# Will this change to a Trainium2 kernel pass its check?

The kernel runs 4 model parts in a row (lintf, samvit, mingru, tinystar) on the 8 cores of one Trainium2 chip. It is written with Tile and Bass and kept as a source tree under src/, which a build step joins into one file. The check builds it, runs it in the instruction-level simulator with the race detector on, and compares the outputs with a reference. The source before the change passes.

## The change

~~~diff
--- a/src/lintf/second.py
+++ b/src/lintf/second.py
@@ -2,15 +2,18 @@
 from src.common.kit import OP, P
 from src.lintf import plan
 from src.lintf.config import EPS, HT, KT, N, WIDTH
-def output(k, s, half, mixed):
+def projected(k, s, half, mixed=None):
     b = plan.REST[half]
-    x, mix, x2, x2b = k.t["lin_x"], k.t["lin_mix"], k.t["lin_x2"], k.t["lin_x2b"]
+    x, mix = k.t["lin_x"], k.t["lin_mix"]
     residual = lambda m: (x[:, m * P : (m + 1) * P], k.t["ident"][:, half * N : half * N + N])
     w = mm.column_blocks([k.w["lin_wo"]], KT)
     out, m = project.project(k, s, b["out"], w, lambda kt: mix[:, kt, :], KT, KT, N, "lintf_b_o", residual, ready=lambda kt: [mixed])
     mm.idle(k, s, half, b["norm"][0])
-    xb, xf = project.split_sum(k, s, "lin", out, b["out"], [m])
-    s.holds(x, mix, x2, x2b, k.t["ident"], k.t["vec_lintf"], k.slot_of["lin_wo"])
+    s.holds(x, mix, k.t["ident"], k.t["vec_lintf"], k.slot_of["lin_wo"], k.banks[b["out"]])
+    return out, m
+def output(k, s, half, out, m):
+    xb, xf = project.split_sum(k, s, "lin", out, plan.REST[half]["out"], [m])
+    s.holds(k.t["lin_x2"], k.t["lin_x2b"])
     return xf, xb
 def normed(k, s, half, xf, xb):
     b, x2, x2b = plan.REST[half], k.t["lin_x2"], k.t["lin_x2b"]
@@ -18,14 +21,6 @@
     ready = norm.feature_norm(k, s, "lin", x2[:], x2b[:], k.t["lin_hn"], range(KT), WIDTH, EPS, "lintf_g_m", "lintf_b_m", b["norm"], (xf, xb), idle)
     s.holds(x2, x2b, *(k.t["lin_" + n] for n in ("sq", "c", "t", "rstd", "hn")), k.t["ones"], k.t[EPS], k.t["cols_lintf"])
     return ready
-def norm_piece(k, s, half, first):
-    b, x2, n = plan.REST[half], k.t["lin_x2"], "lin"
-    if first:
-        norm.squares(k, s, n, x2[:], k.t["lin_x2b"][:], range(KT), WIDTH, "lintf_b_m", b["norm"], (None, None))
-        s.holds(x2, k.t["lin_x2b"], k.t["lin_sq"], k.t["lin_c"], k.t["ones"], k.banks[b["norm"][1]])
-    else:
-        norm.normalize(k, s, n, x2[:], k.t["lin_hn"], range(KT), WIDTH, EPS, "lintf_g_m", "lintf_b_m", b["norm"])
-        s.holds(*(k.t["lin_" + n] for n in ("c", "t", "rstd", "hn")), k.t[EPS], k.t["cols_lintf"])
 def up(k, s, ring, ready=(None,) * KT):
     h, hid = k.t["lin_hn"], k.t["lin_hid"]
     w = mm.column_blocks([k.w["lin_up0"], k.w["lin_up1"]], 8)
--- a/src/mingru/plan.py
+++ b/src/mingru/plan.py
@@ -32,4 +32,5 @@
 F, U, Y = 4, 5, 6
 OUT, NORM = 7, (None, 0)
 GATE, UP, DOWN, ROWS, IDLE = 1, 2, 3, 4, 5
+TURN = (4, 5, 6, 7)
 
--- a/src/mingru/second.py
+++ b/src/mingru/second.py
@@ -3,29 +3,39 @@
 from src.common.kit import ACT, OP, P
 from src.mingru import plan
 from src.mingru.config import CT, EPS, HT, KT, N, WIDTH
-def attend(k, s):
+def attend(k, s, turner):
     z, own, x2, x2b = (k.t["min_" + n] for n in ("z", "own", "x2", "x2b"))
     residual = lambda m: (k.t["ident"][:], own[:, m, :])
     w = lambda kt, m: k.w["min_wo"][:, kt, m * P : (m + 1) * P]
     out, m = project.project(k, s, plan.OUT, w, lambda kt: z[:, kt, :], CT, KT, N, "mingru_b_o", residual, late=True)
+    turner.turn(2)
     xb, xf = project.split_sum(k, s, "min", out, plan.OUT, [m])
-    idle = (4, 5, plan.IDLE)
-    norm.feature_norm(k, s, "min", x2[:], x2b[:], k.t["min_hm"], range(KT), WIDTH, EPS, "mingru_g_m", None, plan.NORM, (xf, xb), idle)
+    marks = norm.squares(k, s, "min", x2[:], x2b[:], range(KT), WIDTH, None, plan.NORM, (xf, xb), (0, 0, 0))
+    turner.turn(1)
+    ready = norm.normalize(k, s, "min", x2[:], k.t["min_hm"], range(KT), WIDTH, EPS, "mingru_g_m", None, plan.NORM, marks)
     tables.use(k, "silu")
     s.holds(z, own, x2, x2b, *(k.t["min_" + n] for n in ("sq", "t", "rstd", "hm")), k.slot_of["min_wo"])
     s.holds(*(k.t[n] for n in ("ident", "ones", EPS, "vec_mingru", "cols_mingru")))
-def mlp(k, s):
+    return xf, ready
+def mlp(k, s, xf, ready, turner):
     h, act, hid, x2, y = (k.t["min_" + n] for n in ("hm", "act", "hid", "x2", "y"))
     outs, marks = [bank(k, b, [P, HT, N]) for b in (plan.GATE, plan.UP)], []
     for out, name in zip(outs, ("gate", "up")):
         w = mm.column_blocks([k.w[f"min_{name}{i}"] for i in range(3)], KT)
-        marks.append(mm.chain(s.pe, ((out[:, m, :], w(kt, m), h[:, kt, :]) for m in range(HT) for kt in range(KT))))
+        marks.append(mm.chain(s.pe, ((out[:, m, :], w(kt, m), h[:, kt, :]) for m in range(HT) for kt in range(KT)), after=ready[:1]))
+    turner.copy(s.dve.tensor_copy)
+    turner.copy(s.act.copy)
+    turner.copy(s.dve.tensor_copy)
+    turner.turn(3)
     m = s.act.activation(act[:], outs[0], ACT.Silu, after=[marks[0]], last=[k.banks[plan.GATE]])
     m = s.dve.tensor_tensor(hid[:], outs[1], act[:], OP.mult, after=[marks[1], m], last=[k.banks[plan.UP]])
+    turner.copy(s.act.copy)
+    turner.copy(s.act.copy)
+    turner.copy(s.dve.tensor_copy)
     out = bank(k, plan.DOWN, [P, KT, N])
     w = mm.row_blocks([k.w["min_down0"], k.w["min_down1"]], 8)
     m = mm.chain(s.pe, mm.features(lambda m: out[:, m, :], w, lambda kt: hid[:, kt, :], range(HT), range(KT)), after=[m])
-    m = s.dve.tensor_tensor(y[:], out, x2[:], OP.add, after=[m], last=[k.banks[plan.DOWN]])
+    m = s.dve.tensor_tensor(y[:], out, x2[:], OP.add, after=[xf, m], last=[k.banks[plan.DOWN]])
     s.holds(h, act, hid, x2, y, *(k.slot_of[f"min_{n}"] for n in ("gate0", "gate1", "gate2", "down0", "down1")))
     return m
 
--- a/src/mingru/stats.py
+++ b/src/mingru/stats.py
@@ -6,10 +6,11 @@
 def half_bias(k, s, cols):
     s.dve.tensor_scalar(k.t["min_halfb"][:], vectors.column(k, "mingru_b_f"), 1.5, 0.5, OP.add, OP.mult, after=[cols])
     s.holds(k.t["min_halfb"], k.t["cols_mingru"])
-def normed(k, s, m):
+def normed(k, s, m, between):
     x, sq, rs, sh, xg = k.t["sam_y"][:, 0:KT, :], k.t["min_ssq"], k.t["min_srs"], k.t["min_sh"], k.t["min_sxg"]
     g = s.dve.tensor_tensor(xg[:], x, vectors.spread(k, "mingru_g_a", 0, KT, 64), OP.mult, after=[m])
     m = s.act.activation(sq[:], x, ACT.Square, after=[m])
+    between()
     var = bank(k, plan.STATS, [P, 64])
     m = mm.chain(s.pe, ((var, k.t["ones"][:], sq[:, kt, :]) for kt in range(KT)), after=[m])
     m = norm.inverse_root(k, s, rs[:], var, 1.0 / WIDTH, EPS, [m], last=[k.banks[plan.STATS]])
--- a/src/schedule.py
+++ b/src/schedule.py
@@ -27,7 +27,7 @@
 from src.tinystar import second as tin_second
 SLOTS = 16
 FLAT = "p a b -> p (a b)"
-ORDER = [*range(16), 6, 7, 8, 9, 1, 11, 12, 13, 14, 0, 2]
+ORDER = [*range(16), 6, 7, 8, 9, 1, 11, 12, 13, 14, 2, 3]
 PLANS = (consts.PLAN, vectors.PLAN, lin_plan.TENSORS, sam_plan.TENSORS, min_plan.TENSORS, tin_plan.TENSORS)
 def run(tc, ins, outs):
     with ExitStack() as es:
@@ -65,7 +65,7 @@
         vectors.columns(k, s, "lintf", 2)
     k.filler = sam_bias.filler(k)
     with section(k, "lin_attend1") as s:
-        x2 = lin_second.output(k, s, 1, mix.mixed(k, s, 1, mix.state(k, s)))
+        x2 = lin_second.output(k, s, 1, *lin_second.projected(k, s, 1, mix.mixed(k, s, 1, mix.state(k, s))))
         ready = lin_second.normed(k, s, 1, *x2)
         tables.use(k, "gelu")
         ring = Ring(*lin_plan.REST[1]["ring"])
@@ -77,12 +77,9 @@
 def first_half_mixed(k):
     with section(k, "lin_mixed0") as s:
         mix.mixed(k, s, 0)
-def first_half_output(k):
-    with section(k, "lin_output0") as s:
-        lin_second.output(k, s, 0, None)
-def first_half_norm(k, first):
+def first_half_norm(k):
     with section(k, "lin_norm0") as s:
-        lin_second.norm_piece(k, s, 0, first)
+        lin_second.normed(k, s, 0, None, None)
 def first_half_mlp(k):
     with section(k, "lin_mlp0") as s:
         ring = Ring(*lin_plan.REST[0]["ring"])
@@ -124,8 +121,6 @@
     take(1, "flag_sums")
     with section(k, "sam_own") as s:
         sam_second.own(k, s)
-    first_half_output(k)
-    first_half_norm(k, True)
     tables.use(k, "ln_exp")
 def mingru(k, take):
     with section(k, "sam_finish") as s:
@@ -133,19 +128,18 @@
     exchange.all_gather(k, "x", k.t["min_x"][:], k.t["sam_y"][:, 0:4, :].rearrange(FLAT), "R p c -> S p R c")
     with section(k, "min_stats") as s:
         s.raises(k.t["flag_normed"], s.dve)
-        stats.normed(k, s, None)
+        between = []
+        stats.normed(k, s, None, lambda: between.extend(lin_second.projected(k, s, 0)))
     exchange.all_gather(k, "normed", k.t["min_h"][:], k.t["min_sh"][:].rearrange(FLAT), "R p c -> S p R c")
     take(2, "flag_normed", pause=1.5)
-    first_half_norm(k, False)
+    with section(k, "lin_output0") as s:
+        lin_second.output(k, s, 0, between[0], None)
+    first_half_norm(k)
     tables.use(k, "silu")
-    with section(k, "tin_pair_keys") as s:
-        tin_keys.pair_keys(k, s)
-    with section(k, "tin_turn") as s:
-        tin_keys.turn(k, s, range(6))
     with section(k, "tin_cols") as s:
         vectors.columns(k, s, "tinystar", 4)
     with section(k, "sam_rows") as s:
-        rows.to_rows(k, s, k.t["sam_y"], k.t["sam_rows"][:], sam_plan.ROWS, copy=s.dve.tensor_copy)
+        rows.to_rows(k, s, k.t["sam_y"], k.t["sam_rows"][:], sam_plan.ROWS)
         s.holds(k.t["sam_y"], k.t["sam_rows"], k.t["ident"])
     with section(k, "min_gates") as s:
         s.raises(k.t["flag_z"], s.dve)
@@ -155,6 +149,8 @@
     take(6, "flag_z")
     with section(k, "min_own") as s:
         own.run(k, s)
+    with section(k, "tin_pair_keys") as s:
+        tin_keys.pair_keys(k, s)
     first_half_mlp(k)
     outputs.send(k, "y1")
     outputs.send(k, "y0", 0)
@@ -162,10 +158,9 @@
     take(2)
     outputs.store(k, "y1")
     outputs.store(k, "y0")
-    with section(k, "min_attend") as s:
-        min_second.attend(k, s)
-    with section(k, "min_mlp") as s:
-        min_second.mlp(k, s)
+    with section(k, "min_last") as s:
+        turner = tin_keys.Turner(k, s, min_plan.TURN)
+        min_second.mlp(k, s, *min_second.attend(k, s, turner), turner)
     tables.use(k, "ln_exp")
 def tinystar(k, take):
     with section(k, "tin_attention") as s:
--- a/src/tinystar/attention.py
+++ b/src/tinystar/attention.py
@@ -25,14 +25,14 @@
     out, m = scores(k, s, 0, queries)
     a = s.dve.tensor_reduce(m1[:], out.rearrange("p j c -> p c j"), X, OP.max, after=[m])
     out, m = scores(k, s, 1, ())
-    b = s.dve.tensor_reduce(m2[:], out.rearrange("p j c -> p c j"), X, OP.max, after=[m])
+    b = s.act.copy(m2[:], out, after=[m])
     out, m = scores(k, s, 2, [new_key])
-    mm.idle(k, s, 7, plan.OUT)
-    m = s.dve.tensor_tensor(m1[:], m1[:], m2[:], OP.max, after=[a, b, m])
-    m = s.dve.tensor_tensor(m3[:], m1[:], out[:, 0, :], OP.max, after=[m])
+    m = s.dve.tensor_tensor(m1[:], m1[:], out[:, 0, :], OP.max, after=[a, m])
+    a = s.dve.tensor_tensor(m3[:], m2[:, 0, :], m2[:, 1, :], OP.max, after=[b])
+    a = s.dve.tensor_tensor(m3[:], m3[:], m2[:, 2, :], OP.max, after=[a])
+    m = s.dve.tensor_tensor(m3[:], m3[:], m1[:], OP.max, after=[a, m])
     tp = bank(k, plan.MAX, [72, 2, P], BF)
     m = mm.transposes(s.pe, ((tp[:, i, :], m3[:, i * 72 : i * 72 + 72]) for i in range(2)), k.t["ident"][:], after=[m])
-    mm.idle(k, s, 3, plan.OUT)
     m = s.dve.tensor_reduce(mx[:], tp, X, OP.max, negate=True, after=[m])
     diagonal = k.t["ident"][0:72, 0:72].unsqueeze(1).broadcast_to([72, 2, 72])
     m = s.dve.tensor_tensor(d[:], diagonal, mx[:].unsqueeze(2).broadcast_to([72, 2, 72]), OP.mult, after=[m])
@@ -56,7 +56,7 @@
     sums = lambda out: [[(out, k.t["ones"][:], p[:, j, :], [ready[j]]) for j in range(7)]]
     md = softmax.inverse_sums(k, s, plan.DEN, [P, 144], sums, rinv[:], any_size=True)
     m = mm.chain(s.pe, mms + [(out, vn[:], p[:, 6, :], [new_value])], after=[paired])
-    mm.idle(k, s, 4, plan.OUT)
+    mm.idle(k, s, 2, plan.OUT)
     cut = lambda t, a, u: t[a * 64 : a * 64 + 64, :].rearrange("p (c a t u) -> p a u t c", c=PAIRS, a=2, u=2)[:, a, u]
     mine = lambda a: mix[a * 64 : a * 64 + 64].rearrange("p t (c a) -> p a t c", a=2)
     after, marks = [m, md], []
--- a/src/tinystar/keys.py
+++ b/src/tinystar/keys.py
@@ -27,18 +27,22 @@
     tail = pair_up(k, s, "tin_k", k.slot_of["lin_wk"])
     for a in (0, 64):
         s.dve.tensor_copy(tail[:, :, a : a + 64], k.w["tin_k_tail"])
-def turn(k, s, pairs):
-    main, tail, kt, tt = k.w["tin_k2"], k.w["tin_k2_tail"], k.t["tin_kt"], k.t["tin_tt"]
-    ring = Ring(*plan.TURN)
-    for c in pairs:
-        b, credit = ring.take()
-        ps = bank(k, b, [P, 6, P], BF)
-        tiles = [(ps[:, j, :], main[:, c, j].rearrange("p a e -> p (a e)")) for j in range(MAIN)] + [(ps[:, MAIN, :], tail[:, c, :])]
-        m = mm.transposes(s.pe, tiles, k.t["ident"][:], after=credit)
-        copy = (s.dve.tensor_copy, s.act.copy)[c % 3 == 1]
-        copy(kt[:, c], ps[:, 0:MAIN], after=[m])
-        ring.free(b, copy(tt[:, c], ps[:, MAIN]))
-    s.holds(kt, tt, k.t["ident"], k.slot_of["lin_wk"], *(k.banks[b] for b in plan.TURN))
+class Turner:
+    def __init__(self, k, s, banks):
+        self.k, self.s, self.ring, self.next, self.turned = k, s, Ring(*banks), 0, []
+        s.holds(k.t["tin_kt"], k.t["tin_tt"], k.t["ident"], k.slot_of["lin_wk"], *(k.banks[b] for b in banks))
+    def turn(self, n):
+        k, main, tail = self.k, self.k.w["tin_k2"], self.k.w["tin_k2_tail"]
+        for c in range(self.next, self.next + n):
+            b, credit = self.ring.take()
+            ps = bank(k, b, [P, 6, P], BF)
+            tiles = [(ps[:, j, :], main[:, c, j].rearrange("p a e -> p (a e)")) for j in range(MAIN)] + [(ps[:, MAIN, :], tail[:, c, :])]
+            self.turned.append((c, b, ps, mm.transposes(self.s.pe, tiles, k.t["ident"][:], after=credit)))
+        self.next += n
+    def copy(self, copy):
+        c, b, ps, m = self.turned.pop(0)
+        copy(self.k.t["tin_kt"][:, c], ps[:, 0:MAIN], after=[m])
+        self.ring.free(b, copy(self.k.t["tin_tt"][:, c], ps[:, MAIN]))
 def pair_values(k, s):
     tail = pair_up(k, s, "tin_v", k.slot_of["tin_k"])
     m = s.dve.memset(tail, 0.0)
--- a/src/tinystar/plan.py
+++ b/src/tinystar/plan.py
@@ -13,7 +13,7 @@
     ("odd", "tin_h", [P, 6, 12], BF),
     ("odd", "tin_qs", [P, 6, 12], BF),
     ("odd", "tin_m1", [P, 144], F32),
-    ("odd", "tin_m2", [P, 144], F32),
+    ("odd", "tin_m2", [P, 3, 144], BF),
     ("odd", "tin_m3", [P, 144], BF),
     ("odd", "tin_m", [72, 2], F32),
     ("odd", "tin_d", [72, 2, 72], BF),
@@ -35,7 +35,6 @@
     ("odd", "tin_y", [P, 6, 12], BF),
     ("recv", "tin_rows", [96, 768], BF),
 ]
-TURN = (1, 2)
 NORM_A = (0, 1)
 Q, SWAP, KN, VN = 2, 3, 4, 0
 S, MAX = (5, 6, 7), 1
~~~

## Review

The diff edits ORDER, the first_half functions and the order of the sections in src/schedule.py, and moves tin_pair_keys behind min_own. The question for src/schedule.py lines 1 to 80 is what ORDER indexes.

~~~text
$ cat -n src/schedule.py | sed -n '1,80p'
1	from contextlib import ExitStack
2	from src import outputs, setup
3	from src.common import arena, consts, exchange, mm, rows, tables, vectors
4	from src.common.kit import Kit
5	from src.common.ring import Ring
6	from src.common.section import section
7	from src.common.stream import Stream
8	from src.lintf import loads as lin_loads
9	from src.lintf import mix, norm_in, query, state
10	from src.lintf import plan as lin_plan
11	from src.lintf import second as lin_second
12	from src.mingru import gates, own, stats
13	from src.mingru import loads as min_loads
14	from src.mingru import plan as min_plan
15	from src.mingru import second as min_second
16	from src.samvit import attention as sam_attention
17	from src.samvit import bias as sam_bias
18	from src.samvit import loads as sam_loads
19	from src.samvit import plan as sam_plan
20	from src.samvit import project_in
21	from src.samvit import second as sam_second
22	from src.tinystar import attention as tin_attention
23	from src.tinystar import keys as tin_keys
24	from src.tinystar import loads as tin_loads
25	from src.tinystar import plan as tin_plan
26	from src.tinystar import queries
27	from src.tinystar import second as tin_second
28	SLOTS = 16
29	FLAT = "p a b -> p (a b)"
30	ORDER = [*range(16), 6, 7, 8, 9, 1, 11, 12, 13, 14, 0, 2]
31	PLANS = (consts.PLAN, vectors.PLAN, lin_plan.TENSORS, sam_plan.TENSORS, min_plan.TENSORS, tin_plan.TENSORS)
32	def run(tc, ins, outs):
33	    with ExitStack() as es:
34	        k = Kit(tc, ins, outs)
35	        es.enter_context(arena.placed(k, PLANS, SLOTS, min_plan.APART))
36	        k.gathers = outputs.gathers(k)
37	        es.enter_context(exchange.opened(k, k.gathers))
38	        es.enter_context(tc.manual_schedule())
39	        groups = [*lin_loads.loads(ins), *sam_loads.loads(ins), *min_loads.loads(ins), *tin_loads.loads(ins)]
40	        groups[15:15] = [tin_loads.past(ins, "k")]
41	        groups[24:24] = [tin_loads.past(ins, "v")]
42	        take = Stream(k, groups, ORDER).take
43	        setup.first(k, take)
44	        lintf(k, take)
45	        samvit(k, take)
46	        mingru(k, take)
47	        tinystar(k, take)
48	def warm(k, n, b):
49	    with section(k, "warm") as s:
50	        mm.idle(k, s, n, b)
51	def lintf(k, take):
52	    with section(k, "lin_in") as s:
53	        s.raises(k.t["flag_state"], s.act, s.dve)
54	        state.run(k, s, norm_in.run(k, s, norm_in.stats(k, s)))
55	    exchange.all_gather(k, "state", k.t["lin_parts"][:], k.t["lin_part"][:].rearrange(FLAT), "R p c -> S p R c")
56	    take(7, "flag_state", pause=1.5)
57	    with section(k, "lin_q") as s:
58	        query.run(k, s)
59	    with section(k, "sam_bias_in") as s:
60	        sam_bias.prepare(k, s)
61	    vectors.load(k, "samvit", k.pool)
62	    vectors.load(k, "mingru", k.pool)
63	    setup.zeros(k)
64	    with section(k, "cols_lintf") as s:
65	        vectors.columns(k, s, "lintf", 2)
66	    k.filler = sam_bias.filler(k)
67	    with section(k, "lin_attend1") as s:
68	        x2 = lin_second.output(k, s, 1, mix.mixed(k, s, 1, mix.state(k, s)))
69	        ready = lin_second.normed(k, s, 1, *x2)
70	        tables.use(k, "gelu")
71	        ring = Ring(*lin_plan.REST[1]["ring"])
72	        sam_bias.collect(k, s, ring)
73	        lin_second.down(k, s, ring, 1, x2[0], lin_second.up(k, s, ring, ready))
74	    tables.use(k, "ln_exp")
75	    with section(k, "cols_samvit") as s:
76	        vectors.columns(k, s, "samvit", 3)
77	def first_half_mixed(k):
78	    with section(k, "lin_mixed0") as s:
79	        mix.mixed(k, s, 0)
80	def first_half_output(k):
~~~

ORDER lists slots, and Stream receives groups with the past keys inserted at index 15 and past values at 24; lines 1 to 80 did not show Stream itself. Following first_half_output and the mingru hunks, the question for lines 80 to 159 is which sections and takes stand in the old order.

~~~text
$ cat -n src/schedule.py | sed -n '80,159p'
80	def first_half_output(k):
81	    with section(k, "lin_output0") as s:
82	        lin_second.output(k, s, 0, None)
83	def first_half_norm(k, first):
84	    with section(k, "lin_norm0") as s:
85	        lin_second.norm_piece(k, s, 0, first)
86	def first_half_mlp(k):
87	    with section(k, "lin_mlp0") as s:
88	        ring = Ring(*lin_plan.REST[0]["ring"])
89	        marks = lin_second.up(k, s, ring)
90	        tables.use(k, "ln_exp")
91	        m = lin_second.down(k, s, ring, 0, None, marks)
92	        rows.to_rows(k, s, k.t["lin_y0"], k.t["lin_rows0"][:], lin_plan.REST[0]["rows"], [m])
93	        s.holds(k.t["lin_rows0"])
94	def samvit(k, take):
95	    with section(k, "sam_norm") as s:
96	        project_in.normed(k, s)
97	    with section(k, "sam_k") as s:
98	        s.raises(k.t["flag_k"], s.act)
99	        project_in.keys(k, s)
100	    exchange.pair_swap(k, "k", [(k.t["sam_k"][:, 1], k.t["sam_k"][:, 0])])
101	    take(7, "flag_k")
102	    with section(k, "sam_v") as s:
103	        project_in.values(k, s)
104	    exchange.pair_swap(k, "v", [(k.t["sam_v"][64:128, :], k.t["sam_v"][0:64, :])])
105	    with section(k, "sam_q") as s:
106	        project_in.queries(k, s)
107	        rows.to_rows(k, s, k.t["lin_y1"], k.t["lin_rows1"][:], lin_plan.REST[1]["rows"])
108	        s.holds(k.t["lin_rows1"], k.t["lin_y1"])
109	    outputs.send(k, "y0", 1)
110	    vectors.load(k, "tinystar", k.pool)
111	    first_half_mixed(k)
112	    with section(k, "sam_attention") as s:
113	        sam_second.attend(k, s, sam_attention.run(k, s))
114	    exchange.pair_swap(k, "hidden_in", [(k.t["sam_hp"][:], k.t["sam_ho"][:])])
115	    tables.use(k, "gelu")
116	    with section(k, "sam_up_own") as s:
117	        sam_second.up(k, s, "o")
118	    with section(k, "min_cols") as s:
119	        stats.half_bias(k, s, vectors.columns(k, s, "mingru", 0))
120	    with section(k, "sam_sums") as s:
121	        s.raises(k.t["flag_sums"], s.act)
122	        sam_second.sums(k, s)
123	    exchange.pair_swap(k, "sums", [(k.t["sam_recv"][:], k.t["sam_send"][:])])
124	    take(1, "flag_sums")
125	    with section(k, "sam_own") as s:
126	        sam_second.own(k, s)
127	    first_half_output(k)
128	    first_half_norm(k, True)
129	    tables.use(k, "ln_exp")
130	def mingru(k, take):
131	    with section(k, "sam_finish") as s:
132	        sam_second.finish(k, s, 4)
133	    exchange.all_gather(k, "x", k.t["min_x"][:], k.t["sam_y"][:, 0:4, :].rearrange(FLAT), "R p c -> S p R c")
134	    with section(k, "min_stats") as s:
135	        s.raises(k.t["flag_normed"], s.dve)
136	        stats.normed(k, s, None)
137	    exchange.all_gather(k, "normed", k.t["min_h"][:], k.t["min_sh"][:].rearrange(FLAT), "R p c -> S p R c")
138	    take(2, "flag_normed", pause=1.5)
139	    first_half_norm(k, False)
140	    tables.use(k, "silu")
141	    with section(k, "tin_pair_keys") as s:
142	        tin_keys.pair_keys(k, s)
143	    with section(k, "tin_turn") as s:
144	        tin_keys.turn(k, s, range(6))
145	    with section(k, "tin_cols") as s:
146	        vectors.columns(k, s, "tinystar", 4)
147	    with section(k, "sam_rows") as s:
148	        rows.to_rows(k, s, k.t["sam_y"], k.t["sam_rows"][:], sam_plan.ROWS, copy=s.dve.tensor_copy)
149	        s.holds(k.t["sam_y"], k.t["sam_rows"], k.t["ident"])
150	    with section(k, "min_gates") as s:
151	        s.raises(k.t["flag_z"], s.dve)
152	        gates.run(k, s)
153	    tables.use(k, "gelu")
154	    exchange.all_to_all(k, "z", k.t["min_z"][:], k.t["min_zs"][:].rearrange(FLAT), "R p (S c) -> S p R c")
155	    take(6, "flag_z")
156	    with section(k, "min_own") as s:
157	        own.run(k, s)
158	    first_half_mlp(k)
159	    outputs.send(k, "y1")
~~~

Lines 80 to 159 showed takes of 7, 1, 2 and 6, after the take of 7 at line 56, tin_pair_keys in front of take(6), and outputs sent after first_half_mlp. The Stream class named at line 42 and the new ring of keys need their definitions; the question is where Stream, section, Ring, holds, raises and slot_of are written.

~~~text
$ grep -rnE 'class |def section|def holds|def raises|slot_of|take\(|def (placed|past|loads|turn|bank|idle|late|split_sum|squares|normalize|feature_norm|to_rows)\b' src
src/tinystar/queries.py:24:    s.holds(h, qs, q, k.t["swap"], k.t["ident"], k.t["vec_tinystar"], k.slot_of["tin_wq"], k.banks[plan.SWAP])
src/tinystar/queries.py:34:    s.holds(kn, vn, k.slot_of["tin_wkk"])
src/tinystar/attention.py:71:    s.holds(vn, rinv, mix, tmp, p, k.t["ones"], k.t["swap"], k.slot_of["tin_k"], *(k.banks[b] for b in (plan.MIX, plan.ACROSS)))
src/tinystar/loads.py:6:def past(ins, c):
src/tinystar/loads.py:9:def loads(ins):
src/tinystar/keys.py:24:    s.holds(slot, k.slot_of[name])
src/tinystar/keys.py:27:    tail = pair_up(k, s, "tin_k", k.slot_of["lin_wk"])
src/tinystar/keys.py:30:def turn(k, s, pairs):
src/tinystar/keys.py:34:        b, credit = ring.take()
src/tinystar/keys.py:41:    s.holds(kt, tt, k.t["ident"], k.slot_of["lin_wk"], *(k.banks[b] for b in plan.TURN))
src/tinystar/keys.py:43:    tail = pair_up(k, s, "tin_v", k.slot_of["tin_k"])
src/tinystar/second.py:14:    s.holds(y, mix, x2, x2b, hn, *(k.t["tin_" + n] for n in ("sq", "c", "t", "rstd")), k.slot_of["tin_wo"])
src/tinystar/second.py:25:    s.holds(k.t["tin_hh"], hid, part, k.t["ident"], k.t["vec_tinystar"], k.slot_of["tin_up0"])
src/samvit/project_in.py:14:    s.holds(h, k.t["ident"], k.t["vec_samvit"], k.slot_of["sam_wk"])
src/samvit/project_in.py:23:    s.holds(h, k.t["ident"], k.t["vec_samvit"], k.slot_of["sam_wv"])
src/samvit/project_in.py:29:    s.holds(h, q, k.t["ident"], k.t["vec_samvit"], k.slot_of["sam_wq"], k.banks[plan.Q])
src/samvit/loads.py:2:def loads(ins):
src/samvit/second.py:14:    s.holds(y, mix, x2, x2b, h, *(k.t["sam_" + n] for n in ("sq", "c", "t", "rstd")), k.slot_of["sam_wo"])
src/samvit/second.py:20:    s.holds(h, hid, k.t["ident"], k.t["vec_samvit"], k.slot_of["sam_up0"], k.slot_of["sam_up1"])
src/samvit/second.py:25:    s.holds(k.t["sam_hid" + who], k.slot_of["sam_down0"], k.slot_of["sam_down1"])
src/schedule.py:56:    take(7, "flag_state", pause=1.5)
src/schedule.py:101:    take(7, "flag_k")
src/schedule.py:124:    take(1, "flag_sums")
src/schedule.py:138:    take(2, "flag_normed", pause=1.5)
src/schedule.py:155:    take(6, "flag_z")
src/schedule.py:162:    take(2)
src/common/mm.py:9:class Filler:
src/common/mm.py:21:def idle(k, s, n, b, after=()):
src/common/norm.py:16:def squares(k, s, tag, x, xb, kts, width, shift, banks, after, idle=(0, 0, 0)):
src/common/norm.py:31:def normalize(k, s, tag, x, h, kts, width, eps, gain, shift, banks, after=(None, None)):
src/common/norm.py:44:def feature_norm(k, s, tag, x, xb, h, kts, width, eps, gain, shift, banks, after, idle=(0, 0, 0)):
src/common/section.py:3:class Lane:
src/common/section.py:24:class Section:
src/common/section.py:29:    def holds(self, *tensors):
src/common/section.py:31:    def raises(self, flag, *lanes):
src/common/section.py:42:def section(k, name):
src/common/kit.py:8:class Kit:
src/common/kit.py:13:        self.t, self.banks, self.w, self.slot_of, self.filler = {}, [], {}, {}, None
src/common/arena.py:36:def placed(k, plans, slots, apart=()):
src/common/arena.py:48:def bank(k, i, shape, dtype=F32, base=0):
(63 lines in all)
~~~

The grep showed line 27 of src/tinystar/keys.py handing the slot of lin_wk to pair_up for tin_k, and left Stream out of the first forty lines. The question in src/common/stream.py, the module imported at schedule.py line 7, is which slot each group gets.

~~~text
$ cat -n src/common/stream.py | sed -n '1,60p'
1	from math import prod
2	from src.common.arena import SLOT
3	from src.common.kit import P
4	RUN = 1024
5	SEMS = 4
6	PATTERNS = {1: ("p (a) -> p a",), 2: ("p (a b) -> p a b",), 3: ("p (a b c) -> p a b c",)}
7	def whole(src, *shape):
8	    return [(lambda v: v, src)], shape
9	def strips(run, src, *shape):
10	    n = shape[-1]
11	    return [(lambda v, c=c: v[:, :, c : min(c + run, n)], src[:, :, c : min(c + run, n)]) for c in range(0, n, run)], shape
12	def cols(w, lo=0, hi=None, run=RUN):
13	    hi = w.shape[1] if hi is None else hi
14	    return strips(run, w[:, lo:hi].rearrange("(k p) n -> p k n", p=P), w.shape[0] // P, hi - lo)
15	def rows(w, lo, hi, run=RUN):
16	    return strips(run, w[lo * P : hi * P, :].rearrange("(k p) n -> p k n", p=P), hi - lo, w.shape[1])
17	def side_by_side(*ws):
18	    kk, n = ws[0].shape
19	    pieces = [(lambda v, i=i: v[:, :, i, :], w[:, :].rearrange("(k p) n -> p k n", p=P)) for i, w in enumerate(ws)]
20	    return pieces, (kk // P, len(ws), n)
21	class Stream:
22	    def __init__(self, k, groups, order):
23	        self.k, self.groups, self.order, self.next = k, list(groups), order, 0
24	        self.sems = [k.tc.alloc_semaphore(f"load{i}") for i in range(SEMS)]
25	        self.gates = k.tc.alloc_semaphore("gate")
26	    def load(self):
27	        k, i, group, sem = self.k, self.order[self.next], self.groups[self.next], self.sems[self.next % SEMS]
28	        slot, at, n, done = k.slots[i], 0, 0, {}
29	        with k.tc.tile_critical(name=f"load{self.next}", done=done):
30	            for name, (pieces, shape) in group:
31	                size = prod(shape)
32	                view = slot[:, at : at + size].rearrange(*PATTERNS[len(shape)], **dict(zip("abc", shape)))
33	                for select, src in pieces:
34	                    k.sp.dma_start(out=select(view), in_=src).then_inc(sem, 16)
35	                    n += 16
36	                k.w[name], k.slot_of[name] = view, slot
37	                at += size
38	            assert at <= SLOT, group
39	            done[(sem, n)] = [slot[:]]
40	        self.next += 1
41	    def gate(self, names, sent=False, pause=0):
42	        k, ts = self.k, [self.k.t[name][:] for name in names]
43	        with k.tc.tile_critical(name=f"gate{self.next}", done={(self.gates, 1): ts}):
44	            (k.sp.clobber_nop if sent else k.sp.keepalive_nop)([k.sp.lower_ap(t) for t in ts])
45	            if pause:
46	                k.sp.nop(cycle_cnt=int(pause * 1200))
47	            k.sp.nop().then_inc(self.gates, 1)
48	    def take(self, n, *names, sent=False, pause=0):
49	        if names:
50	            self.gate(names, sent, pause)
51	        for _ in range(n):
52	            self.load()
~~~

The same grep result shows pair_up and the slots in src/tinystar/keys.py, which the diff rewrites. The question for lines 1 to 60 is which bytes pair_keys reads and writes.

~~~text
$ cat -n src/tinystar/keys.py | sed -n '1,60p'
1	from src.common import mm
2	from src.common.arena import bank
3	from src.common.kit import BF, OP, P
4	from src.common.ring import Ring
5	from src.tinystar import plan
6	from src.tinystar.config import FAR, MAIN, PAIRS
7	def masks(k, s):
8	    m = k.t["tin_masks"]
9	    view = m[:].rearrange("p i (c a h) -> p i c a h", c=PAIRS, a=2)
10	    z = s.pool.memset(m[:], 0.0)
11	    s.pool.memset(view[0:64, 0, :, 1, :], FAR, after=[z])
12	    s.pool.memset(view[64:128, 0, :, 0, :], FAR)
13	    by_seq = m[:, 1].rearrange("p (b h) -> p b h", h=12)
14	    s.pool.affine_select(by_seq, by_seq, [[-1, 12], [0, 12]], OP.is_equal, FAR, base=0, channel_multiplier=1)
15	    for name in ("q", "kn", "vn"):
16	        s.pool.memset(k.t["tin_" + name][:], 0.0)
17	    s.holds(m, *(k.t["tin_" + n] for n in ("q", "kn", "vn")))
18	def pair_up(k, s, name, slot):
19	    main = k.w[name].rearrange("p (c a) (j e) -> p c a j e", a=2, e=64)
20	    dst = slot[:, 0:3840].rearrange("p (c j a e) -> p c j a e", c=PAIRS, j=MAIN, a=2)
21	    for a in range(2):
22	        s.dve.tensor_copy(dst[:, :, :, a, :], main[:, :, a])
23	    k.w[name + "2"], k.w[name + "2_tail"] = dst, slot[:, 3840:4608].rearrange("p (c e) -> p c e", c=PAIRS)
24	    s.holds(slot, k.slot_of[name])
25	    return k.w[name + "2_tail"]
26	def pair_keys(k, s):
27	    tail = pair_up(k, s, "tin_k", k.slot_of["lin_wk"])
28	    for a in (0, 64):
29	        s.dve.tensor_copy(tail[:, :, a : a + 64], k.w["tin_k_tail"])
30	def turn(k, s, pairs):
31	    main, tail, kt, tt = k.w["tin_k2"], k.w["tin_k2_tail"], k.t["tin_kt"], k.t["tin_tt"]
32	    ring = Ring(*plan.TURN)
33	    for c in pairs:
34	        b, credit = ring.take()
35	        ps = bank(k, b, [P, 6, P], BF)
36	        tiles = [(ps[:, j, :], main[:, c, j].rearrange("p a e -> p (a e)")) for j in range(MAIN)] + [(ps[:, MAIN, :], tail[:, c, :])]
37	        m = mm.transposes(s.pe, tiles, k.t["ident"][:], after=credit)
38	        copy = (s.dve.tensor_copy, s.act.copy)[c % 3 == 1]
39	        copy(kt[:, c], ps[:, 0:MAIN], after=[m])
40	        ring.free(b, copy(tt[:, c], ps[:, MAIN]))
41	    s.holds(kt, tt, k.t["ident"], k.slot_of["lin_wk"], *(k.banks[b] for b in plan.TURN))
42	def pair_values(k, s):
43	    tail = pair_up(k, s, "tin_v", k.slot_of["tin_k"])
44	    m = s.dve.memset(tail, 0.0)
45	    for a in (0, 64):
46	        last = s.dve.tensor_copy(tail[a : a + 64, :, a : a + 64], k.w["tin_v_tail"][a : a + 64], after=[m])
47	    return last
~~~

Stream.load gives load i slot ORDER[i] and semaphore i mod 4, and pair_keys copies tin_k into the slot of lin_wk, which the diff's Turner reads late in min_last. Open hazards: slot reuse by loads 25 and 26, counts of the four load semaphores, PSUM banks 4 to 7. Which lintf group carries each index?

~~~text
$ grep -rnE '^ +.*(cols\(|rows\(|whole\(|side_by_side\(|strips\(|"(lin|sam|min|tin)_[a-z0-9]+", ?s|\[\(")|return \[|past|^ +\[|^def|^ +\]|^ +for' src/lintf/loads.py
2:def loads(ins):
3:    yield [("lin_wk", cols(ins["lintf_w_k"])), ("lin_wv", cols(ins["lintf_w_v"]))]
4:    yield [("lin_wq", cols(ins["lintf_w_q"])), ("lin_wo", cols(ins["lintf_w_o"]))]
5:    for i in range(2):
6:        yield [(f"lin_up{i}", cols(ins["lintf_w_mup"], i * 1024, i * 1024 + 1024))]
7:    for i in range(2):
8:        yield [(f"lin_down{i}", rows(ins["lintf_w_mdown"], i * 8, i * 8 + 8))]
~~~

The lintf groups come first in the list at schedule.py line 39. In which index, and so in which slot, do the samvit, mingru and tinystar weights of the remaining load lists named on that line lie?

~~~text
$ grep -rnE 'stream\.|(rows|cols|whole|side_by_side|strips)\(|"(sam|min|tin|lin)_(w|up|down|gate|k|v|z|f|h)[a-z0-9_]*"\), |def (loads|past)' src
src/tinystar/attention.py:54:    mms = [(out[:, cols(c)], main[:, c, j].rearrange("p a e -> p (a e)"), p[:, j, cols(c)], [ready[j]]) for j in range(MAIN) for c in range(PAIRS)]
src/tinystar/attention.py:55:    mms += [(out[:, cols(c)], tail[:, c, :], p[:, 5, cols(c)], [ready[5]]) for c in range(PAIRS)]
src/tinystar/loads.py:3:    main = whole(past[:, 0, 0:640, :].rearrange("b (p j) e -> p b (j e)", j=5), 12, 320)
src/tinystar/loads.py:6:def past(ins, c):
src/tinystar/loads.py:9:def loads(ins):
src/tinystar/loads.py:10:    yield [("tin_wq", cols(ins["tinystar_w_q"]))]
src/tinystar/loads.py:11:    yield [("tin_wkk", side_by_side(ins["tinystar_w_k"], ins["tinystar_w_k"])), ("tin_wv", cols(ins["tinystar_w_v"]))]
src/tinystar/loads.py:12:    yield [("tin_wo", cols(ins["tinystar_w_o"]))]
src/tinystar/loads.py:13:    yield [("tin_up0", cols(ins["tinystar_w_up"])), ("tin_down0", rows(ins["tinystar_w_down"], 0, 3))]
src/samvit/loads.py:2:def loads(ins):
src/samvit/loads.py:4:        yield [("sam_w" + w, cols(ins["samvit_w_" + w], run=384))]
src/samvit/loads.py:6:        yield [(f"sam_up{i}", cols(ins["samvit_w_up"], i * 768, i * 768 + 768, run=384))]
src/samvit/loads.py:8:        yield [(f"sam_down{i}", rows(ins["samvit_w_down"], i * 6, i * 6 + 6, run=384))]
src/schedule.py:92:        rows.to_rows(k, s, k.t["lin_y0"], k.t["lin_rows0"][:], lin_plan.REST[0]["rows"], [m])
src/schedule.py:107:        rows.to_rows(k, s, k.t["lin_y1"], k.t["lin_rows1"][:], lin_plan.REST[1]["rows"])
src/schedule.py:148:        rows.to_rows(k, s, k.t["sam_y"], k.t["sam_rows"][:], sam_plan.ROWS, copy=s.dve.tensor_copy)
src/schedule.py:182:        rows.to_rows(k, s, k.t["min_y"], k.t["min_rows"][:], min_plan.ROWS)
src/schedule.py:195:            rows.to_rows(k, s, y, out, tin_plan.ROWS[i], [m], copy)
src/common/stream.py:7:def whole(src, *shape):
src/common/stream.py:9:def strips(run, src, *shape):
src/common/stream.py:12:def cols(w, lo=0, hi=None, run=RUN):
src/common/stream.py:14:    return strips(run, w[:, lo:hi].rearrange("(k p) n -> p k n", p=P), w.shape[0] // P, hi - lo)
src/common/stream.py:15:def rows(w, lo, hi, run=RUN):
src/common/stream.py:16:    return strips(run, w[lo * P : hi * P, :].rearrange("(k p) n -> p k n", p=P), hi - lo, w.shape[1])
src/common/stream.py:17:def side_by_side(*ws):
src/common/rows.py:4:def to_rows(k, s, y, rows, b, after=(), copy=None):
src/mingru/plan.py:30:APART = [(("lin_x2", "lin_hn", "lin_hid", "lin_y0"), ("min_own", "min_zs")), (("lin_x2", "lin_hn"), ("min_th", "min_feed", "min_side", "min_keep", "min_shut", "min_trail"))]
src/mingru/loads.py:2:def loads(ins):
src/mingru/loads.py:3:    yield [("min_w3", side_by_side(*(ins["mingru_w_" + c] for c in "yuf")))]
src/mingru/loads.py:4:    yield [("min_wo", rows(ins["mingru_w_o"], 0, 8))]
src/mingru/loads.py:7:        yield [(f"min_gate{i}", cols(ins["mingru_w_mgate"], *at)), (f"min_up{i}", cols(ins["mingru_w_mup"], *at))]
src/mingru/loads.py:8:    yield [("min_down0", rows(ins["mingru_w_mdown"], 0, 8))]
src/mingru/loads.py:9:    yield [("min_down1", rows(ins["mingru_w_mdown"], 8, 12))]
src/lintf/state.py:11:def by_rows(k, b, w, bias):
src/lintf/state.py:18:    kp, mms = by_rows(k, plan.K, k.w["lin_wk"], "lintf_b_k")
src/lintf/state.py:20:    vp, mms = by_rows(k, plan.V, k.w["lin_wv"], "lintf_b_v")
src/lintf/loads.py:2:def loads(ins):
src/lintf/loads.py:3:    yield [("lin_wk", cols(ins["lintf_w_k"])), ("lin_wv", cols(ins["lintf_w_v"]))]
src/lintf/loads.py:4:    yield [("lin_wq", cols(ins["lintf_w_q"])), ("lin_wo", cols(ins["lintf_w_o"]))]
src/lintf/loads.py:6:        yield [(f"lin_up{i}", cols(ins["lintf_w_mup"], i * 1024, i * 1024 + 1024))]
(41 lines in all)
~~~

Groups 25 and 26 are tin_wo and tin_up0, and slots 2 and 3 begin with lin_up0 and lin_up1; the second grep gave the weights only up to its cut. The diff's Turner holds banks 4 to 7 and slot lin_wk. How does src/common/section.py release a tile, by holds or by last?

~~~text
$ cat -n src/common/section.py | sed -n '1,70p'
1	from contextlib import contextmanager
2	NAMES = ("pe", "act", "dve", "pool")
3	class Lane:
4	    def __init__(self, name, engine, sem, done):
5	        self.engine, self.sem, self.done, self.n, self.passed = engine, sem, done, 0, {}
6	        self.serial = name == "pool"
7	    def wait(self, *marks):
8	        for lane, n in sorted(filter(None, marks), key=lambda m: m[0] is not self):
9	            if self.passed.get(id(lane), 0) < n:
10	                self.engine.wait_ge(lane.sem, n)
11	                self.passed[id(lane)] = n
12	    def count(self, inst, last=()):
13	        inst.then_inc(self.sem, 1)
14	        self.n += 1
15	        if last:
16	            self.done.setdefault((self.sem, self.n), []).extend(t[:] for t in last)
17	        return self, self.n
18	    def __getattr__(self, name):
19	        call = getattr(self.engine, name)
20	        def counted(*args, after=(), last=(), **kw):
21	            self.wait(*after, (self, self.n) if self.serial else None)
22	            return self.count(call(*args, **kw), last)
23	        return counted
24	class Section:
25	    def __init__(self, k):
26	        self.done, self.held, self.flags = {}, [], []
27	        self.lanes = [Lane(n, getattr(k, n), k.sems[n], self.done) for n in NAMES]
28	        self.pe, self.act, self.dve, self.pool = self.lanes
29	    def holds(self, *tensors):
30	        self.held += [t[:] for t in tensors]
31	    def raises(self, flag, *lanes):
32	        for lane in lanes:
33	            lane.engine.clobber_nop([lane.engine.lower_ap(flag[:])])
34	        self.flags += [(lane, flag) for lane in lanes]
35	    def close(self):
36	        for lane in self.lanes:
37	            if lane.n:
38	                self.done.setdefault((lane.sem, lane.n), []).extend(self.held)
39	        for lane, flag in self.flags:
40	            self.done.setdefault((lane.sem, lane.n), []).append(flag[:])
41	@contextmanager
42	def section(k, name):
43	    s = Section(k)
44	    with k.tc.tile_critical(name=name, done=s.done):
45	        yield s
46	        s.close()
~~~

section.py shows that order between the engines inside a section comes from the marks alone, and that holds adds every used lane's last count, while last adds earlier ones. The diff lets lin_mix, lin_x and tin_kt live at new times. How does src/common/arena.py place tiles?

~~~text
$ cat -n src/common/arena.py | sed -n '1,60p'
1	from contextlib import contextmanager
2	from src.common.kit import BF, F32, P
3	PRIVATE = ("const", "recv", "keys")
4	SHARED = ("even", "odd")
5	SLOT = 4608
6	def size_of(shape, dtype):
7	    n = 4 if dtype == F32 else 2
8	    for s in shape[1:]:
9	        n *= s
10	    return (n + 31) // 32 * 32
11	def layout(plans, slots):
12	    end = {r: 0 for r in PRIVATE + SHARED}
13	    spots = {}
14	    for plan in plans:
15	        at = {r: end[r] if r in PRIVATE else 0 for r in end}
16	        for region, name, shape, dtype, *over in plan:
17	            assert name not in spots, name
18	            if over:
19	                spots[name] = spots[over[0]]
20	                continue
21	            spots[name] = (region, at[region])
22	            at[region] += size_of(shape, dtype)
23	        for r in end:
24	            end[r] = max(end[r], at[r])
25	    base, total = {}, slots * SLOT * 2
26	    for r in PRIVATE + SHARED:
27	        base[r], total = total, total + end[r]
28	    return {name: base[region] + at for name, (region, at) in spots.items()}, total
29	def check_apart(plans, spots, apart):
30	    size = {name: size_of(shape, dtype) for plan in plans for _, name, shape, dtype, *_ in plan}
31	    for ones, others in apart:
32	        for a in ones:
33	            for b in others:
34	                assert spots[a] + size[a] <= spots[b] or spots[b] + size[b] <= spots[a], (a, b)
35	@contextmanager
36	def placed(k, plans, slots, apart=()):
37	    nc = k.nc
38	    spots, total = layout(plans, slots)
39	    check_apart(plans, spots, apart)
40	    with nc.sbuf_tensor("arena", [P, total // 2], BF) as arena:
41	        base = nc.lookup_mloc(arena).addr
42	        for plan in plans:
43	            for _, name, shape, dtype, *_ in plan:
44	                k.t[name] = nc.alloc_sbuf_tensor_at(name, list(shape), dtype, offset=base + spots[name])
45	        k.slots = [nc.alloc_sbuf_tensor_at(f"slot{i}", [P, SLOT], BF, offset=base + i * SLOT * 2) for i in range(slots)]
46	        k.banks = [nc.alloc_psum_tensor(f"bank{i}", [P, 512], F32) for i in range(8)]
47	        yield
48	def bank(k, i, shape, dtype=F32, base=0):
49	    n = 1
50	    for s in shape[1:]:
51	        n *= s
52	    ap = k.banks[i][:, :]
53	    if dtype == BF:
54	        ap = ap.bitcast(BF)
55	    ap = ap[base : base + shape[0], 0:n]
56	    if len(shape) == 3:
57	        ap = ap.rearrange("p (a b) -> p a b", a=shape[1])
58	    return ap
~~~

arena.py restarts the even and odd regions at 0 for every plan, so lintf and mingru tiles of one region can share bytes, and only APART pairs are asserted. projected now reads lin_mix and lin_x inside min_stats. Where do the min tiles and the banks STATS, OUT and ROWS lie in src/mingru/plan.py?

~~~text
$ cat -n src/mingru/plan.py | sed -n '1,36p'
1	from src.common.kit import BF, F32, P
2	TENSORS = [
3	    ("recv", "min_h", [P, 8, 256], BF),
4	    ("recv", "min_x", [P, 8, 256], BF),
5	    ("odd", "min_sh", [P, 4, 64], BF),
6	    ("odd", "min_srs", [P, 64], F32),
7	    ("recv", "min_z", [P, 8, 40], BF),
8	    ("odd", "min_ssq", [P, 4, 64], BF),
9	    ("odd", "min_sxg", [P, 4, 64], F32),
10	    ("even", "min_own", [P, 4, 40], BF),
11	    ("const", "min_halfb", [P, 1], F32),
12	    ("even", "min_th", [P, 320], F32),
13	    ("even", "min_feed", [P, 320], F32),
14	    ("even", "min_side", [P, 320], F32),
15	    ("even", "min_keep", [P, 320], F32),
16	    ("even", "min_shut", [P, 320], F32),
17	    ("even", "min_trail", [P, 320], F32),
18	    ("even", "min_zs", [P, 8, 40], BF),
19	    ("even", "min_x2", [P, 4, 40], F32),
20	    ("even", "min_x2b", [P, 4, 40], BF),
21	    ("even", "min_sq", [P, 4, 40], BF),
22	    ("even", "min_t", [P, 4, 40], F32),
23	    ("even", "min_rstd", [P, 40], F32),
24	    ("even", "min_hm", [P, 4, 40], BF),
25	    ("even", "min_act", [P, 12, 40], F32, "min_th"),
26	    ("even", "min_hid", [P, 12, 40], BF, "min_keep"),
27	    ("even", "min_y", [P, 4, 40], BF),
28	    ("even", "min_rows", [40, 512], BF),
29	]
30	APART = [(("lin_x2", "lin_hn", "lin_hid", "lin_y0"), ("min_own", "min_zs")), (("lin_x2", "lin_hn"), ("min_th", "min_feed", "min_side", "min_keep", "min_shut", "min_trail"))]
31	STATS = 3
32	F, U, Y = 4, 5, 6
33	OUT, NORM = 7, (None, 0)
34	GATE, UP, DOWN, ROWS, IDLE = 1, 2, 3, 4, 5
~~~

arena.py overlays the shared regions; besides the mingru plan, one other plan that may share them is the lintf plan. Where do lin_mix, lin_x, lin_x2, lin_x2b and lin_hn lie, and which banks does REST give to half 0 in src/lintf/plan.py?

~~~text
$ cat -n src/lintf/plan.py | sed -n '1,60p'
1	from src.common.kit import BF, F32, P
2	TENSORS = [
3	    ("even", "lin_x", [P, 512], BF),
4	    ("even", "lin_st", [P, 6], F32),
5	    ("even", "lin_mv", [P, 2], F32),
6	    ("even", "lin_rs", [P, 1], F32),
7	    ("even", "lin_xn", [P, 512], BF),
8	    ("even", "lin_h", [P, 4, P], BF),
9	    ("even", "lin_min", [P, 512], F32),
10	    ("even", "lin_k", [P, 512], BF),
11	    ("even", "lin_v", [P, 4, 129], BF),
12	    ("even", "lin_part", [P, 4, 65], BF),
13	    ("recv", "lin_parts", [P, 8, 260], BF),
14	    ("even", "lin_q", [P, 4, P], BF),
15	    ("even", "lin_sbd", [P, 4, P], BF),
16	    ("even", "lin_ksum", [P, 4, 1], F32),
17	    ("even", "lin_qk", [P, 4, 64], BF),
18	    ("even", "lin_r", [P, 4, 64], F32, "lin_xn"),
19	    ("even", "lin_mix", [P, 4, 64], BF),
20	    ("even", "lin_x2", [P, 4, 64], F32),
21	    ("even", "lin_x2b", [P, 4, 64], BF, "lin_xn"),
22	    ("even", "lin_sq", [P, 4, 64], BF),
23	    ("even", "lin_c", [P, 4, 64], F32, "lin_k"),
24	    ("even", "lin_t", [P, 4, 64], F32, "lin_v"),
25	    ("even", "lin_rstd", [P, 64], F32, "lin_part"),
26	    ("even", "lin_hn", [P, 4, 64], BF),
27	    ("even", "lin_hid", [P, 16, 64], BF, "lin_min"),
28	    ("even", "lin_y0", [P, 4, 64], BF),
29	    ("even", "lin_y1", [P, 4, 64], BF),
30	    ("even", "lin_rows1", [64, 512], BF, "lin_h"),
31	]
32	TP, COLS, K, V, STATE, Q, TOTAL = (0, 1, 4, 5), 7, 2, 3, (4, 5), 6, 7
33	REST = {
34	    1: dict(den=0, num=1, out=2, norm=(3, 4), ring=(7, 5, 6), rows=0),
35	    0: dict(den=0, num=1, out=2, norm=(3, 0), ring=(1, 2, 3), rows=0),
36	}
~~~

Lin even tiles and min_stats odd tiles lie in different regions, half 0 projects in bank 2 against STATS 3, and OUT is bank 7, which TURN reuses. min_last merges two sections, so hm needs marks. In src/common/norm.py, do squares and normalize cover xf, xb and each kt with ready[0]?

~~~text
$ cat -n src/common/norm.py | sed -n '1,60p'
1	from src.common import mm, vectors
2	from src.common.arena import bank
3	from src.common.kit import ACT, OP, P
4	def spread(ap, n, m):
5	    return ap.unsqueeze(1).broadcast_to([P, n, m])
6	def inverse_root(k, s, out, var, scale, eps, after, last=()):
7	    m = s.act.activation(out, var, ACT.Ln, bias=k.t[eps][:], scale=scale, after=after, last=last)
8	    return s.act.activation(out, out, ACT.Exp, scale=-0.5, after=[m])
9	def reciprocal(k, s, out, in_, eps, after, last=()):
10	    m = s.act.activation(out, in_, ACT.Ln, bias=k.t[eps][:] if eps else 0.0, after=after, last=last)
11	    return s.act.activation(out, out, ACT.Exp, scale=-1.0, after=[m])
12	def affine(s, who, out, in_, g, b, after):
13	    if who == "act":
14	        return s.act.activation(out, in_, ACT.Identity, bias=b, scale=g, after=after)
15	    return s.dve.tensor_scalar(out, in_, g, b, OP.mult, OP.add, after=after)
16	def squares(k, s, tag, x, xb, kts, width, shift, banks, after, idle=(0, 0, 0)):
17	    _, nd, n = x.shape
18	    sq, src, m = k.t[f"{tag}_sq"], x, after[0]
19	    if shift is not None:
20	        tot = bank(k, banks[0], [P, n])
21	        m = mm.chain(s.pe, ((tot, k.t["ones"][:], xb[:, kt, :]) for kt in kts), after=[after[1]])
22	        src = k.t[f"{tag}_c"][:]
23	        m = s.dve.scalar_tensor_tensor(src, spread(tot, nd, n), -1.0 / width, x, OP.mult, OP.add, after=[m, after[0]], last=[k.banks[banks[0]]])
24	    mm.idle(k, s, idle[0], banks[1])
25	    centred = m
26	    m = s.act.activation(sq[:], src, ACT.Square, after=[m])
27	    var = bank(k, banks[1], [P, n])
28	    m = mm.chain(s.pe, ((var, k.t["ones"][:], sq[:, kt, :]) for kt in kts), after=[m], last=[sq])
29	    mm.idle(k, s, idle[1], idle[2])
30	    return centred, m
31	def normalize(k, s, tag, x, h, kts, width, eps, gain, shift, banks, after=(None, None)):
32	    _, nd, n = x.shape
33	    nk = len(kts)
34	    t, rstd, src = k.t[f"{tag}_t"], k.t[f"{tag}_rstd"], x if shift is None else k.t[f"{tag}_c"][:]
35	    for lo, hi in ((0, nd), (nd, nk)):
36	        if hi > lo:
37	            g = s.dve.tensor_tensor(t[:, lo:hi, :], src[:, kts[lo] : kts[lo] + hi - lo, :], vectors.spread(k, gain, lo, hi, n), OP.mult, after=[after[0]])
38	    m = inverse_root(k, s, rstd[:], bank(k, banks[1], [P, n]), 1.0 / width, eps, [after[1]], last=[k.banks[banks[1]]])
39	    out = h if shift is None else t
40	    m = s.dve.tensor_tensor(out[:, 0:nk, :], t[:, 0:nk, :], spread(rstd[:], nk, n), OP.mult, after=[g, m])
41	    if shift is not None:
42	        m = s.dve.tensor_tensor(h[:, 0:nk, :], t[:, 0:nk, :], vectors.spread(k, shift, 0, nk, n), OP.add, after=[m])
43	    return [m] * nk
44	def feature_norm(k, s, tag, x, xb, h, kts, width, eps, gain, shift, banks, after, idle=(0, 0, 0)):
45	    marks = squares(k, s, tag, x, xb, kts, width, shift, banks, after, idle)
46	    return normalize(k, s, tag, x, h, kts, width, eps, gain, shift, banks, marks)
~~~

norm.py line 43 returns one mark for every kt, so ready[:1] covers all of hm; squares and normalize wait on xf, and their later ACT and DVE marks follow the earlier work of those engines. Still unread are split_sum, Ring, mm and the SBUF total for the larger tin_m2. Does the changed kernel pass?

## Verdict

1. The change turns keys inside min_last, projects half 0 in min_stats and moves two loads. 2. Slots: keys.py 18-29 copies tin_k into the slot of lin_wk, group 0, slot 0. The old ORDER sent load 25 (tin_wo) there; the new one sends loads 25 and 26 to slots 2 and 3, those of lin_up0 and lin_up1. As neither goes to slot 0, it stays intact; their take(2) follows first_half_mlp, and the holds in up were not read. Semaphores still go by load index mod 4 (stream.py 27). 3. Bytes: lin_mix and lin_x lie in even, the min tiles that min_stats writes (min_ssq, min_srs, min_sh, min_sxg) in odd. Half 0 projects in bank 2, STATS is 3. 4. Merged section: between its engines only marks order it (section.py). norm.py 43 repeats one mark, so ready[:1] covers hm; y now waits on xf. 5. Bank 7 weighs most: attend's OUT is turned into by the fourth pair. PE first passes the Square mark and ready[0], later on ACT and DVE than split_sum, so its reads are likely done. Banks 4 and 5 return by ring credit. 6. No cycle appears: the first three copies precede Silu and need only earlier PE work. 7. Open: split_sum's engines, Ring, line 161, and room for tin_m2, which grows from 576 to 864 bytes per partition; each is weighed as likely harmless. The rounded maximum equals the old bf16 m3.

Forecast: passes.

## The check

~~~text
tile_stack_lintf_samvit_mingru_tinystar.py: 50 modules, 1606 lines
Relative error of output 0 in the simulator: 2.576e-03
Relative error of output 1 in the simulator: 3.557e-03
Relative error of output 2 in the simulator: 4.569e-03
Relative error of output 3 in the simulator: 5.099e-03
1 passed
~~~

## What the pass rests on

The check passed with errors from 2.576e-03 to 5.099e-03; split_sum and Ring stay unread. Slots 2 and 3 for loads 25 and 26 now look decisive. What stands between pair_keys, take(2) and min_last in the changed src/schedule.py?

~~~text
$ cat -n src/schedule.py | sed -n '136,200p'
136	        lin_second.output(k, s, 0, between[0], None)
137	    first_half_norm(k)
138	    tables.use(k, "silu")
139	    with section(k, "tin_cols") as s:
140	        vectors.columns(k, s, "tinystar", 4)
141	    with section(k, "sam_rows") as s:
142	        rows.to_rows(k, s, k.t["sam_y"], k.t["sam_rows"][:], sam_plan.ROWS)
143	        s.holds(k.t["sam_y"], k.t["sam_rows"], k.t["ident"])
144	    with section(k, "min_gates") as s:
145	        s.raises(k.t["flag_z"], s.dve)
146	        gates.run(k, s)
147	    tables.use(k, "gelu")
148	    exchange.all_to_all(k, "z", k.t["min_z"][:], k.t["min_zs"][:].rearrange(FLAT), "R p (S c) -> S p R c")
149	    take(6, "flag_z")
150	    with section(k, "min_own") as s:
151	        own.run(k, s)
152	    with section(k, "tin_pair_keys") as s:
153	        tin_keys.pair_keys(k, s)
154	    first_half_mlp(k)
155	    outputs.send(k, "y1")
156	    outputs.send(k, "y0", 0)
157	    warm(k, 4, 3)
158	    take(2)
159	    outputs.store(k, "y1")
160	    outputs.store(k, "y0")
161	    with section(k, "min_last") as s:
162	        turner = tin_keys.Turner(k, s, min_plan.TURN)
163	        min_second.mlp(k, s, *min_second.attend(k, s, turner), turner)
164	    tables.use(k, "ln_exp")
165	def tinystar(k, take):
166	    with section(k, "tin_attention") as s:
167	        ready = queries.normed(k, s)
168	        q = queries.spread_heads(k, s, ready)
169	        mk, mv = queries.new_key_value(k, s)
170	        less = tin_attention.maxima(k, s, q, mk)
171	        paired = tin_keys.pair_values(k, s)
172	        p = tin_attention.probabilities(k, s, less)
173	        tin_second.attend(k, s, tin_attention.values(k, s, p, mv, paired))
174	    tables.use(k, "gelu")
175	    exchange.all_gather(k, "step", k.t["tin_hh"][:], k.t["tin_hn"][:].rearrange(FLAT), "R p c -> S p R c")
176	    with section(k, "min_rows") as s:
177	        rows.to_rows(k, s, k.t["min_y"], k.t["min_rows"][:], min_plan.ROWS)
178	        s.holds(k.t["min_y"], k.t["min_rows"], k.t["ident"])
179	    outputs.send(k, "y2")
180	    warm(k, 7, 2)
181	    with section(k, "tin_mlp") as s:
182	        tin_second.mlp(k, s)
183	    exchange.all_to_all(k, "step_sums", k.t["tin_parts"][:], k.t["tin_part"][:].rearrange(FLAT), "R p (S c) -> S p R c")
184	    outputs.store(k, "y2")
185	    warm(k, 8, 5)
186	    with section(k, "tin_finish") as s:
187	        m = tin_second.finish(k, s)
188	        for i, copy in enumerate((s.act.copy, s.dve.tensor_copy)):
189	            y, out = k.t["tin_y"][:, 3 * i : 3 * i + 3, :], k.t["tin_rows"][0:12, 384 * i : 384 * i + 384]
190	            rows.to_rows(k, s, y, out, tin_plan.ROWS[i], [m], copy)
191	        s.holds(k.t["tin_rows"])
192	    outputs.finish(k)
~~~

Which lines in src/tinystar read tin_wo or the paired keys tin_k2 and the turned keys tin_kt and tin_tt?

~~~text
$ grep -rnE 'tin_wo|tin_k2|tin_kt|tin_tt|tin_k_tail|tinystar_w_o|HT =|KT =|"tin_hn"|PAIRS|MAIN =' src/tinystar
src/tinystar/config.py:2:PAIRS = 6
src/tinystar/config.py:4:KT = 6
src/tinystar/config.py:7:HT = 3
src/tinystar/config.py:11:MAIN = 5
src/tinystar/plan.py:3:    ("keys", "tin_kt", [P, 6, 5, P], BF),
src/tinystar/plan.py:4:    ("keys", "tin_tt", [P, 6, P], BF),
src/tinystar/plan.py:30:    ("odd", "tin_hn", [P, 6, 12], BF),
src/tinystar/attention.py:5:from src.tinystar.config import KT, MAIN, PAIRS
src/tinystar/attention.py:17:        mms += [(out[:, j % 3, c * 24 : c * 24 + 24], kt[:, c, j, :], qc(c)) for c in range(PAIRS)]
src/tinystar/attention.py:19:        mms += [(out[:, 2, c * 24 : c * 24 + 24], tt[:, c, :], qc(c)) for c in range(PAIRS)] + [(out[:, 2, :], k.t["ident"][:], mask[:, 0, :])]
src/tinystar/attention.py:54:    mms = [(out[:, cols(c)], main[:, c, j].rearrange("p a e -> p (a e)"), p[:, j, cols(c)], [ready[j]]) for j in range(MAIN) for c in range(PAIRS)]
src/tinystar/attention.py:55:    mms += [(out[:, cols(c)], tail[:, c, :], p[:, 5, cols(c)], [ready[5]]) for c in range(PAIRS)]
src/tinystar/attention.py:60:    cut = lambda t, a, u: t[a * 64 : a * 64 + 64, :].rearrange("p (c a t u) -> p a u t c", c=PAIRS, a=2, u=2)[:, a, u]
src/tinystar/attention.py:65:    across = bank(k, plan.ACROSS, [P, KT, PAIRS])
src/tinystar/loads.py:12:    yield [("tin_wo", cols(ins["tinystar_w_o"]))]
src/tinystar/keys.py:6:from src.tinystar.config import FAR, MAIN, PAIRS
src/tinystar/keys.py:9:    view = m[:].rearrange("p i (c a h) -> p i c a h", c=PAIRS, a=2)
src/tinystar/keys.py:20:    dst = slot[:, 0:3840].rearrange("p (c j a e) -> p c j a e", c=PAIRS, j=MAIN, a=2)
src/tinystar/keys.py:23:    k.w[name + "2"], k.w[name + "2_tail"] = dst, slot[:, 3840:4608].rearrange("p (c e) -> p c e", c=PAIRS)
src/tinystar/keys.py:29:        s.dve.tensor_copy(tail[:, :, a : a + 64], k.w["tin_k_tail"])
src/tinystar/keys.py:33:        s.holds(k.t["tin_kt"], k.t["tin_tt"], k.t["ident"], k.slot_of["lin_wk"], *(k.banks[b] for b in banks))
src/tinystar/keys.py:35:        k, main, tail = self.k, self.k.w["tin_k2"], self.k.w["tin_k2_tail"]
src/tinystar/keys.py:44:        copy(self.k.t["tin_kt"][:, c], ps[:, 0:MAIN], after=[m])
src/tinystar/keys.py:45:        self.ring.free(b, copy(self.k.t["tin_tt"][:, c], ps[:, MAIN]))
src/tinystar/second.py:10:    w = mm.column_blocks([k.w["tin_wo"]], KT)
src/tinystar/second.py:14:    s.holds(y, mix, x2, x2b, hn, *(k.t["tin_" + n] for n in ("sq", "c", "t", "rstd")), k.slot_of["tin_wo"])
~~~

Lines 152 to 163 of src/schedule.py put pair_keys before take(2) and Turner after it, while second.py line 10 reads tin_wo in tinystar; so the last two entries of ORDER decide. Does the kernel fail once load 25 returns to slot 0, and with which message?

ORDER's last entries, 2 and 3, keep load 25 (tin_wo) out of slot 0, where pair_keys leaves the paired keys until Turner transposes them in min_last. With 0 and 2 the load from take(2) stands between that write and those reads. Every access is ordered and goes through the same slot tensor, so neither the race detector nor the read check likely objects: Turner transposes tin_wo's weights as keys, the scores of tinystar change, and its output should miss the reference, while lintf, samvit and mingru should stay right.

~~~diff
--- a/src/schedule.py
+++ b/src/schedule.py
@@ -27,7 +27,7 @@
 from src.tinystar import second as tin_second
 SLOTS = 16
 FLAT = "p a b -> p (a b)"
-ORDER = [*range(16), 6, 7, 8, 9, 1, 11, 12, 13, 14, 2, 3]
+ORDER = [*range(16), 6, 7, 8, 9, 1, 11, 12, 13, 14, 0, 2]
 PLANS = (consts.PLAN, vectors.PLAN, lin_plan.TENSORS, sam_plan.TENSORS, min_plan.TENSORS, tin_plan.TENSORS)
 def run(tc, ins, outs):
     with ExitStack() as es:
~~~

Wrong values are likely: the build and both detectors should accept the kernel, outputs 0 to 2 should keep errors near 2.6e-03 to 4.6e-03, and output 3, likely tinystar's, should exceed the tolerance with a finite error.

~~~text
tile_stack_lintf_samvit_mingru_tinystar.py: 50 modules, 1606 lines
Relative error of output 0 in the simulator: 2.576e-03
Relative error of output 1 in the simulator: 3.557e-03
Relative error of output 2 in the simulator: 4.569e-03
Relative error of output 3 in the simulator: 1.054e-01
E   AssertionError: relative error 1.054240e-01 > 2e-2 in output 3
E   assert 0.10542404013702268 < 0.02
1 failed
~~~

## Why

In src/tinystar/keys.py, pair_keys copies tin_k into the slot of lin_wk, slot 0, and in the changed kernel Turner transposes these paired keys in min_last. In src/schedule.py, take(2) stands between the two; its loads 25 (tin_wo) and 26 (tin_up0) go to slots 2 and 3 by the new end of ORDER. With 0 and 2 instead, output 3 missed the reference (error 1.054e-01, limit 2e-2), while outputs 0 to 2 kept their errors. That run changes both entries together and does not test the marks in min_last or the larger tin_m2.

In these runs, all outputs were right where no load into slot 0 stood between pair_keys and the transposes of its keys, and output 3 was wrong where tin_wo's load did.

Read before the verdict: src/schedule.py:1-80, src/schedule.py:80-159, src/common/stream.py:1-60, src/tinystar/keys.py:1-60, src/common/section.py:1-70, src/common/arena.py:1-60, src/mingru/plan.py:1-36, src/lintf/plan.py:1-60, src/common/norm.py:1-60.
